# Will this change to a Trainium2 kernel pass its check?

The kernel runs 3 model parts in a row (gpt2xl, stablelm, starcoder3) on the 8 cores of one Trainium2 chip. It is written with Tile and Bass and kept as a source tree under src/, which a build step joins into one file. The check builds it, runs it in the instruction-level simulator with the race detector on, and compares the outputs with a reference. The source before the change passes.

## The change

~~~diff
--- a/src/common/gemm.py
+++ b/src/common/gemm.py
@@ -13,11 +13,13 @@
         if t.tensor.name not in seen:
             seen.add(t.tensor.name)
             s.last(m.pe, t)
-def twins(m, s, rows, cols, bank, pairs, *ready):
+def twins(m, s, rows, cols, bank, pairs, *ready, late=(None, None)):
     parts = [bank.f32[a:a + rows, 0:cols] for a in (0, 64)]
     m.pe.wait(*ready, *bank.freed)
     n = len(pairs)
     for k, (lhsT, rhs) in enumerate(pairs):
+        if k == late[0]:
+            m.pe.wait(late[1])
         inst = m.nc.tensor.matmul(parts[k % 2], lhsT, rhs, start=k < 2, stop=k >= n - 2, tile_position=(0, 64 * (k % 2)))
     mark = m.pe.tick(inst)
     _listed(m, s, [bank], pairs)
--- a/src/gpt2xl/down.py
+++ b/src/gpt2xl/down.py
@@ -1,7 +1,7 @@
 from src.common import flip
 from src.gpt2xl import config as c
 def run(m, s, b, banks):
-    nc, at, hid = m.nc, 128 * (c.place(b) % 3), m.hid[c.place(b) // 3]
+    nc, at, hid, hid6 = m.nc, 128 * (c.place(b) % 3), m.hid[c.place(b) // 3], m.hid6[c.place(b) // 3]
     for n, (a, size) in enumerate(c.CHUNKS):
         m.pe.wait(*banks[n].freed)
         for f in range(6):
@@ -9,10 +9,10 @@
     marks = []
     for n, (a, size) in enumerate(c.CHUNKS):
         rows = slice(32 * n, 32 * n + 32)
-        marks.append(m.pe.tick(nc.tensor.matmul(banks[n].f32[:, 0:size], hid[rows, 6, at:at + 128], m.wdn6[rows, :], start=False, stop=True,
+        marks.append(m.pe.tick(nc.tensor.matmul(banks[n].f32[:, 0:size], hid6[rows, at:at + 128], m.wdn6[rows, :], start=False, stop=True,
                                                 tile_position=(32 * n, 0))))
         s.last(m.pe, banks[n].f32)
-    s.last(m.pe, hid, m.wdn, m.wdn6)
+    s.last(m.pe, hid, hid6, m.wdn, m.wdn6)
     for n, (a, size) in enumerate(c.CHUNKS):
         flip.copied(m, s, (m.dve, m.act)[n % 2], m.part[b][:, a:a + size], banks[n].f32[:, 0:size], marks[n], banks[n])
 
--- a/src/gpt2xl/plan.py
+++ b/src/gpt2xl/plan.py
@@ -19,7 +19,8 @@
     m.QT = [p(f"QT{h}", "G", 3072 * h, [128, c.SLOTS, c.HALF]) for h in range(2)]
     m.KTr = [p(f"KTr{h}", "G", 6144 + 3072 * h, [128, c.SLOTS, c.HALF]) for h in range(2)]
     m.V = p("V", "G", 12288, [128, c.BLOCKS, c.SLOTS, 65])
-    m.hid = [p(f"hid{h}", "G", 5376 * h, [128, c.FT, c.HALF]) for h in range(2)]
+    m.hid = [p(f"hid{h}", "G", 5376 * h, [128, 6, c.HALF]) for h in range(2)]
+    m.hid6 = [p(f"hid6{h}", "G", 5376 * h + 4608, [128, c.HALF]) for h in range(2)]
     m.y0 = p("y0own", "G", 10752, [96, c.D])
     m.xres = p("xres", "H", 0, [96, c.D], F32)
     m.wo = p("wo", "A", 0, [128, c.KT, c.D])
--- a/src/gpt2xl/up.py
+++ b/src/gpt2xl/up.py
@@ -13,10 +13,11 @@
         if after_first and not f:
             after_first(read)
         m.act.wait(read)
-        dst = m.hid[half][:, f, :].rearrange("p (b o a) -> p o b a", b=3, o=8)
+        hid = m.hid[half][:, f, :] if f < 6 else m.hid6[half]
+        dst = hid.rearrange("p (b o a) -> p o b a", b=3, o=8)
         mark = m.act.tick(nc.scalar.activation(dst, ps.rearrange("p (o b a) -> p o b a", o=8, b=3), ACT.Gelu_apprx_tanh,
                                                bias=m.cols1[:, 56 + f:57 + f]))
         bank.freed = (mark,)
-        s.last(m.act, bank.f32, m.hid[half], m.cols1)
+        s.last(m.act, bank.f32, hid, m.cols1)
     return read
 
--- a/src/schedule.py
+++ b/src/schedule.py
@@ -126,7 +126,6 @@
     with section(m, "finish2") as s:
         for n in range(2):
             down2.finish(m, s, n, m.bank[2 + 2 * n:4 + 2 * n])
-        warm.keep(m, s, m.bank[7], 6)
     down2.send(m, x)
     with section(m, "scores3") as s:
         past, new = m.bank[1:3], m.bank[3]
@@ -134,13 +133,10 @@
         views, marks = scores3.past_scores(m, s, rotary3.query(m, s, m.bank[0]), past)
         new_mark = scores3.new_scores(m, s, rotary3.key_columns(m, s, m.bank[4], turned), new)
         m.sp.wait(new_mark)
-        warm.keep(m, s, m.bank[7], 2)
     exchanges.store_y0(m, 1)
     with section(m, "values3") as s:
         mark = scores3.minus_max(m, s, views, marks, new_mark, new, past, m.bank[0])
-        warm.keep(m, s, m.bank[7], 2)
         marks = scores3.exponentials(m, s, views, mark, new, past)
-        warm.keep(m, s, m.bank[7], 4)
         values3.run(m, s, marks, m.bank[4], m.bank[5])
         warm.keep(m, s, m.bank[7], 12)
     values3.gather(m, x)
--- a/src/stablelm/down.py
+++ b/src/stablelm/down.py
@@ -4,15 +4,17 @@
 from src.stablelm import config as c
 ALU = mybir.AluOpType
 OWN = slice(64, 96)
+def units(m, f):
+    return m.hid2[f // 5][0:c.frows(f), f % 5, :]
 def chunk(m, s, n, bank):
     a = 512 * n
     ps = bank.f32[:, 0:512]
-    pairs = [(m.hid2[0:c.frows(f), f, 0:128], m.wd2[0:c.frows(f), f, a:a + 512]) for f in range(c.FT)]
+    pairs = [(units(m, f)[:, 0:128], m.wd2[0:c.frows(f), f, a:a + 512]) for f in range(c.FT)]
     mark = gemm.chain(m, s, ps, bank, pairs)
     flip.copied(m, s, (m.dve, m.act)[n % 2], m.part2[n // 2][:, a % 1024:a % 1024 + 512], ps, mark, bank)
 def short_chunks(m, s, n, banks):
     cols = [slice(1024 * n + 512 * g, 1024 * n + 512 * g + 512) for g in range(2)]
-    chains = [[(m.hid2[0:c.frows(f), f, 128:192], m.wd2[0:c.frows(f), f, cols[g]]) for f in range(c.FT)] for g in range(2)]
+    chains = [[(units(m, f)[:, 128:192], m.wd2[0:c.frows(f), f, cols[g]]) for f in range(c.FT)] for g in range(2)]
     outs, mark = gemm.beside(m, s, 64, 512, banks, chains)
     for g, line in enumerate((m.dve, m.act)):
         flip.copied(m, s, line, m.part2[2][0:64, cols[g]], outs[g], mark, banks[g])
--- a/src/stablelm/hidden.py
+++ b/src/stablelm/hidden.py
@@ -16,13 +16,13 @@
         pairs = [(w[:, k, cols], m.h1T[:, 0:12, 16 * k:16 * k + 16]) for k in range(c.KT)]
         out.append((bank.f32[:, 0:c.T], gemm.chain(m, s, bank.f32[:, 0:c.T], bank, pairs)))
     r, gate, up = (128, out[0][0], out[-1][0]) if f < 5 else (64, out[0][0][0:64, :], out[0][0][64:128, :])
-    tmp = m.silu[f % 2][0:r, :]
+    tmp, hid = m.silu[f % 2][0:r, :], m.hid2[f // 5]
     m.act.wait(out[0][1], *m.silu_free[f % 2])
     a = m.act.tick(nc.scalar.activation(tmp, gate, ACT.Silu))
     m.dve.wait(a, out[-1][1])
-    d = m.dve.tick(nc.vector.tensor_tensor(m.hid2[0:r, f, :], tmp, up, ALU.mult))
+    d = m.dve.tick(nc.vector.tensor_tensor(hid[0:r, f % 5, :], tmp, up, ALU.mult))
     banks[0].freed, banks[1].freed, m.silu_free[f % 2] = (a, d) if f == 5 else (a,), (d,), (d,)
     s.last(m.act, banks[0].f32, m.silu[f % 2])
-    s.last(m.dve, banks[f < 5].f32, m.silu[f % 2], m.hid2)
+    s.last(m.dve, banks[f < 5].f32, m.silu[f % 2], hid)
     return out[-1][1]
 
--- a/src/stablelm/plan.py
+++ b/src/stablelm/plan.py
@@ -11,7 +11,7 @@
     m.h1T = p("h1T", "B", 0, [128, 16, 256])
     m.gained = p("gained", "F", 0, [128, 2, 256], F32)
     m.part2 = [p(f"part2{n}", "B", 8448 + 2048 * n, [128, 1024]) for n in range(2)] + [p("part22", "B", 12544, [128, c.D])]
-    m.hid2 = p("hid2", "G", 0, [128, c.FT, c.T])
+    m.hid2 = [p(f"hid2{i}", "G", 1920 * i, [128, n, c.T]) for i, n in enumerate((5, 1))]
     m.silu = [p(f"silu{i}", "G", 2304 + 768 * i, [128, c.T], F32) for i in range(2)]
     m.recv2 = [p(f"recv2{j}", "F", 9600 + 4096 * j, [128, c.D]) for j in range(2)]
     m.y1 = p("y1own", "G", 4096, [96, c.D])
--- a/src/starcoder3/enter.py
+++ b/src/starcoder3/enter.py
@@ -32,10 +32,9 @@
     s.last(m.dve, m.x3, m.st3)
     return mark
 def centre(m, s, mark):
-    root, mark = norm.scales(m, s, m.mv3, c.EPS, norm.aggregate(m, s, m.st3, m.mv3, 4, mark, again=2))
-    ready = [norm.centred(m, s, line, m.xhat3[:, a:b], m.x3[:, a:b], m.mv3, one)
-             for line, a, b, one in ((m.dve, 0, 1408, root), (m.act, 1408, 2048, mark))]
-    m.pool.wait(*ready)
+    root, _ = norm.scales(m, s, m.mv3, c.EPS, norm.aggregate(m, s, m.st3, m.mv3, 4, mark, again=2), bias=False)
+    ready = norm.centred(m, s, m.dve, m.xhat3, m.x3[:, 0:2048], m.mv3, root)
+    m.pool.wait(ready)
     whole = m.pool.tick(m.nc.gpsimd.tensor_copy(m.x3[:, 2048:3072], m.x3[:, 0:1024]))
     s.last(m.pool, m.x3)
     m.stream.load(s, m.x3own, [(m.x3own, m.x3[:, bass.ds(m.pid * 384, 384)])], whole, reads=(m.x3,))
@@ -43,19 +42,20 @@
 def turn(m, s, ready, bank):
     nc = m.nc
     ps = bank.bf16[:, 0:384].rearrange("p (k t) -> p k t", k=16)
-    m.pe.wait(*ready, *bank.freed)
+    m.pe.wait(ready, *bank.freed)
     for k in range(16):
         inst = nc.tensor.transpose(ps[:, k, :], m.xhat3[:, 128 * k:128 * k + 128], m.ident[0:24, 0:24])
     m.dve.wait(m.pe.tick(inst))
     s.last(m.pe, m.xhat3, m.ident, bank.f32)
     marks = []
-    for k, n in ((0, 16), (16, 8)):
-        gain = m.cols2[:, 32 + k:32 + k + n].unsqueeze(2).to_broadcast([128, n, 24])
-        marks.append(m.dve.tick(nc.vector.tensor_tensor(m.gained3[:, k:k + n, :], ps[:, 0:n, :], gain, ALU.mult)))
-    bank.freed = (marks[-1],)
-    m.dve.wait(marks[-1])
-    bias = m.cols2[:, 56:80].unsqueeze(2).to_broadcast([128, 24, 24])
-    mark = m.dve.tick(nc.vector.tensor_tensor(m.h3T, m.gained3, bias, ALU.add))
-    s.last(m.dve, bank.f32, m.gained3, m.h3T, m.cols2)
-    return mark
+    for part, k, n in zip(m.h3T, (0, 16), (16, 8)):
+        gain, bias = (m.cols2[:, a + k:a + k + n].unsqueeze(2).to_broadcast([128, n, 24]) for a in (32, 56))
+        tmp = m.gained3[:, k:k + n, :]
+        mark = m.dve.tick(nc.vector.tensor_tensor(tmp, ps[:, 0:n, :], gain, ALU.mult))
+        m.dve.wait(mark)
+        marks.append(m.dve.tick(nc.vector.tensor_tensor(part, tmp, bias, ALU.add)))
+        s.last(m.dve, part)
+    bank.freed = (mark,)
+    s.last(m.dve, bank.f32, m.gained3, m.cols2)
+    return marks
 
--- a/src/starcoder3/plan.py
+++ b/src/starcoder3/plan.py
@@ -18,7 +18,7 @@
     m.q3low = p("q3low", "H", 0, [24, 448], F32)
     m.y3low = p("y3low", "H", 1792, [24, 384], F32)
     m.mixc = p("mixc", "D", 18432, [128, 24, 24])
-    m.h3T = p("h3T", "G", 8192, [128, c.KT, 24])
+    m.h3T = [p(f"h3T{i}", "G", 8192 + 768 * i, [128, n, 24]) for i, n in enumerate((16, 8))]
     m.q3 = p("q3", "B", 0, [24, 448], F32)
     m.q72 = p("q72", "B", 1792, [72, 128], F32)
     m.kn = p("kn", "B", 2304, [3, 256], F32)
--- a/src/starcoder3/project.py
+++ b/src/starcoder3/project.py
@@ -1,8 +1,8 @@
 from src.common import gemm
 from src.starcoder3 import config as c
 def run(m, s, ready, bank):
-    pairs = [(m.h3T[:, k, :], m.w3[:, k, :]) for k in range(c.KT)] + [(m.ident[0:24, 0:24], m.b3w)]
-    (low, high), mark = gemm.twins(m, s, 24, 448, bank, pairs, ready)
+    pairs = [(m.ident[0:24, 0:24], m.b3w)] + [(m.h3T[k // 16][:, k % 16, :], m.w3[:, k, :]) for k in range(c.KT)]
+    (low, high), mark = gemm.twins(m, s, 24, 448, bank, pairs, ready[0], late=(17, ready[1]))
     gemm.summed(m, s, m.q3, low, high, m.q3low, mark, bank)
 def scatter(m, x):
     x.scatter(m.q72, m.q3[:, 0:384].rearrange("t (h e) -> t h e", h=3), "R (S t) h e -> S (R t h) e")
~~~

## Review

The diff splits hid, hid2 and h3T into separate tiles, reorders the h3T product, and drops several warm.keep calls. Where is each of these names used across src?

~~~text
$ grep -rnE 'hid6|hid2|m\.hid\b|h3T|warm\.keep|twins\(|\.centred\(|norm\.scales|gained3|xhat3' src
src/starcoder3/output.py:11:    (low, high), mark = gemm.twins(m, s, 24, 384, bank, pairs, *marks)
src/starcoder3/project.py:4:    pairs = [(m.h3T[:, k, :], m.w3[:, k, :]) for k in range(c.KT)] + [(m.ident[0:24, 0:24], m.b3w)]
src/starcoder3/project.py:5:    (low, high), mark = gemm.twins(m, s, 24, 448, bank, pairs, ready)
src/starcoder3/plan.py:15:    m.xhat3 = p("xhat3", "D", 14336, [24, 2048])
src/starcoder3/plan.py:21:    m.h3T = p("h3T", "G", 8192, [128, c.KT, 24])
src/starcoder3/plan.py:44:    m.gained3 = p("gained3", "D", 4096, [128, c.KT, 24], F32)
src/starcoder3/enter.py:35:    root, mark = norm.scales(m, s, m.mv3, c.EPS, norm.aggregate(m, s, m.st3, m.mv3, 4, mark, again=2))
src/starcoder3/enter.py:36:    ready = [norm.centred(m, s, line, m.xhat3[:, a:b], m.x3[:, a:b], m.mv3, one)
src/starcoder3/enter.py:48:        inst = nc.tensor.transpose(ps[:, k, :], m.xhat3[:, 128 * k:128 * k + 128], m.ident[0:24, 0:24])
src/starcoder3/enter.py:50:    s.last(m.pe, m.xhat3, m.ident, bank.f32)
src/starcoder3/enter.py:54:        marks.append(m.dve.tick(nc.vector.tensor_tensor(m.gained3[:, k:k + n, :], ps[:, 0:n, :], gain, ALU.mult)))
src/starcoder3/enter.py:58:    mark = m.dve.tick(nc.vector.tensor_tensor(m.h3T, m.gained3, bias, ALU.add))
src/starcoder3/enter.py:59:    s.last(m.dve, bank.f32, m.gained3, m.h3T, m.cols2)
src/schedule.py:119:        warm.keep(m, s, m.bank[7], 8)
src/schedule.py:121:        warm.keep(m, s, m.bank[7], 6)
src/schedule.py:123:        warm.keep(m, s, m.bank[7], 5)
src/schedule.py:129:        warm.keep(m, s, m.bank[7], 6)
src/schedule.py:137:        warm.keep(m, s, m.bank[7], 2)
src/schedule.py:141:        warm.keep(m, s, m.bank[7], 2)
src/schedule.py:143:        warm.keep(m, s, m.bank[7], 4)
src/schedule.py:145:        warm.keep(m, s, m.bank[7], 12)
src/common/gemm.py:16:def twins(m, s, rows, cols, bank, pairs, *ready):
src/gpt2xl/norm1.py:5:    return norm.scales(m, s, mv, c.EPS, norm.stats(m, s, m.xt[b], c.CHUNKS, m.st[b % 2], mv, (loaded, mv_free)), bias=False)[0]
src/gpt2xl/norm1.py:7:    return norm.centred(m, s, m.dve, m.xhat[b % 3], m.xt[b], m.mv[b % 2], scaled, xhat_free)
src/gpt2xl/down.py:4:    nc, at, hid = m.nc, 128 * (c.place(b) % 3), m.hid[c.place(b) // 3]
src/gpt2xl/norm2.py:10:    root, mark = norm.scales(m, s, mv, c.EPS, mark)
src/gpt2xl/norm2.py:11:    ready = [norm.centred(m, s, line, m.xhat2[:, a:b], m.xres[:, a:b], mv, one)
src/gpt2xl/front.py:41:                    warm.keep(m, s, m.bank[7], 5)
src/gpt2xl/plan.py:22:    m.hid = [p(f"hid{h}", "G", 5376 * h, [128, c.FT, c.HALF]) for h in range(2)]
src/gpt2xl/up.py:16:        dst = m.hid[half][:, f, :].rearrange("p (b o a) -> p o b a", b=3, o=8)
src/gpt2xl/up.py:20:        s.last(m.act, bank.f32, m.hid[half], m.cols1)
src/stablelm/down.py:10:    pairs = [(m.hid2[0:c.frows(f), f, 0:128], m.wd2[0:c.frows(f), f, a:a + 512]) for f in range(c.FT)]
src/stablelm/down.py:15:    chains = [[(m.hid2[0:c.frows(f), f, 128:192], m.wd2[0:c.frows(f), f, cols[g]]) for f in range(c.FT)] for g in range(2)]
src/stablelm/plan.py:14:    m.hid2 = p("hid2", "G", 0, [128, c.FT, c.T])
src/stablelm/enter.py:15:    root, mark = norm.scales(m, s, mv, c.EPS, norm.aggregate(m, s, st, mv, 4, mark, again=1))
src/stablelm/enter.py:16:    return (norm.centred(m, s, m.dve, out[:, 0:1600], y, mv, root),
src/stablelm/enter.py:17:            norm.centred(m, s, m.act, out[:, 1600:2048], y[:, 0:448], mv, mark))
src/stablelm/hidden.py:23:    d = m.dve.tick(nc.vector.tensor_tensor(m.hid2[0:r, f, :], tmp, up, ALU.mult))
src/stablelm/hidden.py:26:    s.last(m.dve, banks[f < 5].f32, m.silu[f % 2], m.hid2)
~~~

The grep listed warm.keep at schedule lines 119 to 145. What do the later sections do, what stands between finish2 and the h3T product, and where does each enter, turn and project call lie?

~~~text
$ cat -n src/schedule.py | sed -n '80,159p'
80	    enter3.gather_residual(m, x)
81	    exchanges.send_y0(m, x, 0)
82	    block(m, x, 4, high)
83	    exchanges.store_y0(m, 0)
84	    block(m, x, 5, low)
85	def stablelm_up(m, x):
86	    with section(m, "hidden_a") as s:
87	        for f in range(3):
88	            hidden2.run(m, s, f, m.bank[4 + 2 * (f % 2):6 + 2 * (f % 2)])
89	    with section(m, "finish_b") as s:
90	        finish.run(m, s, (2, 3, 4, 5), m.bank[0:4], c1.CHUNKS)
91	    exchanges.send_y0(m, x, 1)
92	    with section(m, "hidden_b") as s:
93	        names = ((m.w3[:, :, 0:384], "w_q"), (m.w3[:, :, 384:416], "w_k"), (m.w3[:, :, 416:448], "w_v"))
94	        weights(m, s, [(t, "starcoder3_" + name) for t, name in names])
95	        wide = lambda name: m.ins["starcoder3_" + name][None, :].partition_broadcast(24)
96	        m.stream.load(s, m.b3w, [(m.b3w[:, a:a + n], wide(name)) for a, name, n in ((0, "b_q", 384), (384, "b_k", 32), (416, "b_v", 32))])
97	        m.stream.load(s, m.bo3w, [(m.bo3w, wide("b_o"))])
98	        for f in range(3, c2.FT):
99	            hidden2.run(m, s, f, m.bank[4 + 2 * (f % 2):6 + 2 * (f % 2)])
100	        down2.pad(m, s)
101	def stablelm_down(m, x):
102	    for n in range(4):
103	        with section(m, f"down2_{n}") as s:
104	            if not n:
105	                weights(m, s, [(m.wo3, "starcoder3_w_o")])
106	            down2.chunk(m, s, n, m.bank[n])
107	        if n % 2:
108	            enter3.gather_parts(m, x, n // 2)
109	    down2.scatter(m, x, 0)
110	    with section(m, "down2_4") as s:
111	        m.act.tick(m.nc.scalar.activation(m.warm, m.minus_half, mybir.ActivationFunctionType.Exp))
112	        s.last(m.act, m.warm, m.minus_half)
113	        for n in range(2):
114	            down2.short_chunks(m, s, n, m.bank[4 + 2 * n:6 + 2 * n])
115	    down2.scatter(m, x, 1)
116	def starcoder3(m, x):
117	    stablelm_down(m, x)
118	    with section(m, "project3") as s:
119	        warm.keep(m, s, m.bank[7], 8)
120	        ready = enter3.centre(m, s, enter3.rows(m, s, m.bank[0:4]))
121	        warm.keep(m, s, m.bank[7], 6)
122	        h3 = enter3.turn(m, s, ready, m.bank[0])
123	        warm.keep(m, s, m.bank[7], 5)
124	        project3.run(m, s, h3, m.bank[1])
125	    project3.scatter(m, x)
126	    with section(m, "finish2") as s:
127	        for n in range(2):
128	            down2.finish(m, s, n, m.bank[2 + 2 * n:4 + 2 * n])
129	        warm.keep(m, s, m.bank[7], 6)
130	    down2.send(m, x)
131	    with section(m, "scores3") as s:
132	        past, new = m.bank[1:3], m.bank[3]
133	        turned = rotary3.key(m, s)
134	        views, marks = scores3.past_scores(m, s, rotary3.query(m, s, m.bank[0]), past)
135	        new_mark = scores3.new_scores(m, s, rotary3.key_columns(m, s, m.bank[4], turned), new)
136	        m.sp.wait(new_mark)
137	        warm.keep(m, s, m.bank[7], 2)
138	    exchanges.store_y0(m, 1)
139	    with section(m, "values3") as s:
140	        mark = scores3.minus_max(m, s, views, marks, new_mark, new, past, m.bank[0])
141	        warm.keep(m, s, m.bank[7], 2)
142	        marks = scores3.exponentials(m, s, views, mark, new, past)
143	        warm.keep(m, s, m.bank[7], 4)
144	        values3.run(m, s, marks, m.bank[4], m.bank[5])
145	        warm.keep(m, s, m.bank[7], 12)
146	    values3.gather(m, x)
147	    with section(m, "output3") as s:
148	        m.sp.wait(output3.run(m, s, m.bank[6]))
149	    down2.store(m)
150	    output3.send(m, x)
151	def phase(m, sems, outs, *stages):
152	    with exchange.opened(m, outs, sems) as cc:
153	        x = exchange.Phase(m, cc)
154	        for stage in stages:
155	            stage(m, x)
156	        assert x.used == sems
157	def run(m):
158	    prologue(m)
159	    front.run(m)
~~~

The schedule places project3 between warm.keep calls and finish2 after it. Among the hazards to decide are bank sharing, the late wait in twins, slot release of the split tiles, and the removed warm.keep. What do gemm's helpers wait on and free?

~~~text
$ cat -n src/common/gemm.py | sed -n '1,60p'
1	from concourse import mybir
2	def chain(m, s, out, bank, pairs, *ready):
3	    m.pe.wait(*ready, *bank.freed)
4	    n = len(pairs)
5	    for k, (lhsT, rhs) in enumerate(pairs):
6	        inst = m.nc.tensor.matmul(out, lhsT, rhs, start=k == 0, stop=k == n - 1)
7	    mark = m.pe.tick(inst)
8	    _listed(m, s, [bank], pairs)
9	    return mark
10	def _listed(m, s, banks, pairs):
11	    seen = set()
12	    for t in (*(bank.f32 for bank in banks), *(t for pair in pairs for t in pair)):
13	        if t.tensor.name not in seen:
14	            seen.add(t.tensor.name)
15	            s.last(m.pe, t)
16	def twins(m, s, rows, cols, bank, pairs, *ready):
17	    parts = [bank.f32[a:a + rows, 0:cols] for a in (0, 64)]
18	    m.pe.wait(*ready, *bank.freed)
19	    n = len(pairs)
20	    for k, (lhsT, rhs) in enumerate(pairs):
21	        inst = m.nc.tensor.matmul(parts[k % 2], lhsT, rhs, start=k < 2, stop=k >= n - 2, tile_position=(0, 64 * (k % 2)))
22	    mark = m.pe.tick(inst)
23	    _listed(m, s, [bank], pairs)
24	    return parts, mark
25	def beside(m, s, rows, cols, banks, chains, *ready):
26	    outs = [bank.f32[a:a + rows, 0:cols] for bank, a in zip(banks, (0, 64))]
27	    m.pe.wait(*ready, *banks[0].freed, *banks[1].freed)
28	    n = len(chains[0])
29	    for k in range(n):
30	        for g in range(2):
31	            lhsT, rhs = chains[g][k]
32	            inst = m.nc.tensor.matmul(outs[g][:, 0:rhs.shape[-1]], lhsT, rhs, start=k == 0, stop=k == n - 1, tile_position=(0, 64 * g))
33	    mark = m.pe.tick(inst)
34	    _listed(m, s, banks, [*chains[0], *chains[1]])
35	    return outs, mark
36	def summed(m, s, out, low, high, tmp, mark, bank):
37	    m.act.wait(mark)
38	    a = m.act.tick(m.nc.scalar.copy(tmp, low))
39	    m.dve.wait(a)
40	    d = m.dve.tick(m.nc.vector.tensor_tensor(out, tmp, high, mybir.AluOpType.add))
41	    bank.freed = (a, d)
42	    s.last(m.act, tmp, bank.f32)
43	    s.last(m.dve, out, tmp, bank.f32)
~~~

The schedule showed enter3.centre feeding enter3.turn and then project3.run in section project3. Who writes x3, xhat3, gained3 and h3T before the change, and what does each wait on?

~~~text
$ cat -n src/starcoder3/enter.py | sed -n '1,62p'
1	from concourse import bass, mybir
2	from src.common import norm
3	from src.common.consts import rows_of
4	from src.starcoder3 import config as c
5	ALU = mybir.AluOpType
6	def gather_parts(m, x, n):
7	    x.gather(m.p16[n], m.part2[n][1:33:2, :], "R p n -> S (R p) n")
8	    x.gather(m.p8[n], m.part2[n][33:49:2, :], "R p n -> S (R p) n")
9	def gather_residual(m, x):
10	    x.gather(m.y0odd, m.y0[65:80:2, :], "R p n -> S (R p) n")
11	def rows(m, s, banks):
12	    nc, one, odd = m.nc, m.ident[0:24, 0:24], m.y0odd[0:24, :]
13	    for n in range(2):
14	        outs = [bank.f32[a:a + 24, :] for bank, a in zip(banks[2 * n:2 * n + 2], (0, 64))]
15	        m.pe.wait(*banks[2 * n].freed, *banks[2 * n + 1].freed)
16	        for k, (lhsT, t) in enumerate(((rows_of(m, 0, 24), m.p16[n]), (m.pick8, m.p8[n]))):
17	            for g in range(2):
18	                nc.tensor.matmul(outs[g], lhsT, t[:, 512 * g:512 * g + 512], start=not k, stop=False, tile_position=(0, 64 * g))
19	        for g in range(2):
20	            a = 1024 * n + 512 * g
21	            cut, at = min(512, 1600 - a), (0, 64 * g)
22	            if cut < 512:
23	                nc.tensor.matmul(outs[g][:, cut:512], one, odd[:, 0:512 - cut], start=False, stop=False, tile_position=at)
24	            inst = nc.tensor.matmul(outs[g][:, 0:cut], one, odd[:, a:a + cut], start=False, stop=True, tile_position=at)
25	            m.act.wait(m.pe.tick(inst))
26	            mark = m.act.tick(nc.scalar.copy(m.x3[:, a:a + 512], outs[g]))
27	            banks[2 * n + g].freed = (mark,)
28	            m.dve.wait(mark)
29	            mark = m.dve.tick(nc.vector.bn_stats(m.st3[:, 2 * n + g, :], m.x3[:, a:a + 512]))
30	        s.last(m.pe, m.pick, m.pick8, m.p16[n], m.p8[n], m.y0odd, m.ident, *(b.f32 for b in banks[2 * n:2 * n + 2]))
31	        s.last(m.act, m.x3, *(b.f32 for b in banks[2 * n:2 * n + 2]))
32	    s.last(m.dve, m.x3, m.st3)
33	    return mark
34	def centre(m, s, mark):
35	    root, mark = norm.scales(m, s, m.mv3, c.EPS, norm.aggregate(m, s, m.st3, m.mv3, 4, mark, again=2))
36	    ready = [norm.centred(m, s, line, m.xhat3[:, a:b], m.x3[:, a:b], m.mv3, one)
37	             for line, a, b, one in ((m.dve, 0, 1408, root), (m.act, 1408, 2048, mark))]
38	    m.pool.wait(*ready)
39	    whole = m.pool.tick(m.nc.gpsimd.tensor_copy(m.x3[:, 2048:3072], m.x3[:, 0:1024]))
40	    s.last(m.pool, m.x3)
41	    m.stream.load(s, m.x3own, [(m.x3own, m.x3[:, bass.ds(m.pid * 384, 384)])], whole, reads=(m.x3,))
42	    return ready
43	def turn(m, s, ready, bank):
44	    nc = m.nc
45	    ps = bank.bf16[:, 0:384].rearrange("p (k t) -> p k t", k=16)
46	    m.pe.wait(*ready, *bank.freed)
47	    for k in range(16):
48	        inst = nc.tensor.transpose(ps[:, k, :], m.xhat3[:, 128 * k:128 * k + 128], m.ident[0:24, 0:24])
49	    m.dve.wait(m.pe.tick(inst))
50	    s.last(m.pe, m.xhat3, m.ident, bank.f32)
51	    marks = []
52	    for k, n in ((0, 16), (16, 8)):
53	        gain = m.cols2[:, 32 + k:32 + k + n].unsqueeze(2).to_broadcast([128, n, 24])
54	        marks.append(m.dve.tick(nc.vector.tensor_tensor(m.gained3[:, k:k + n, :], ps[:, 0:n, :], gain, ALU.mult)))
55	    bank.freed = (marks[-1],)
56	    m.dve.wait(marks[-1])
57	    bias = m.cols2[:, 56:80].unsqueeze(2).to_broadcast([128, 24, 24])
58	    mark = m.dve.tick(nc.vector.tensor_tensor(m.h3T, m.gained3, bias, ALU.add))
59	    s.last(m.dve, bank.f32, m.gained3, m.h3T, m.cols2)
60	    return mark
~~~

The grep placed h3T at G offset 8192 and gained3 at D 4096. Which other tiles lie in arenas G, D, B and H of the third model part, and at which offsets?

~~~text
$ cat -n src/starcoder3/plan.py | sed -n '1,60p'
1	from src.common.arena import F32
2	from src.starcoder3 import config as c
3	def place(m):
4	    p = m.arena.place
5	    m.KT3 = p("KT3", "A", 24576, [128, c.PAIRS, c.NJ, 128])
6	    m.Kn = p("Kn", "E", 0, [128, c.PAIRS, c.NJ, 128])
7	    m.V3 = p("V3", "E", 0, [128, c.PAIRS, c.NJ, 128])
8	    m.y0odd = p("y0odd", "B", 16896, [64, 1600])
9	    m.w3 = p("w3", "B", 20800, [128, c.KT, 448])
10	    m.wo3 = p("wo3", "C", 0, [128, c.KT, 384])
11	    m.p16 = [p(f"p16{n}", "D", 2048 * n, [128, 1024]) for n in range(2)]
12	    m.p8 = [p(f"p8{n}", "D", 4096 + 2048 * n, [64, 1024]) for n in range(2)]
13	    m.y2 = p("y2", "E", 0, [24, 8, 384])
14	    m.x3 = p("x3", "D", 8192, [24, c.D])
15	    m.xhat3 = p("xhat3", "D", 14336, [24, 2048])
16	    m.y3 = p("y3", "D", 0, [24, 384])
17	    m.x3own = p("x3own", "D", 1024, [24, 384])
18	    m.q3low = p("q3low", "H", 0, [24, 448], F32)
19	    m.y3low = p("y3low", "H", 1792, [24, 384], F32)
20	    m.mixc = p("mixc", "D", 18432, [128, 24, 24])
21	    m.h3T = p("h3T", "G", 8192, [128, c.KT, 24])
22	    m.q3 = p("q3", "B", 0, [24, 448], F32)
23	    m.q72 = p("q72", "B", 1792, [72, 128], F32)
24	    m.kn = p("kn", "B", 2304, [3, 256], F32)
25	    m.vn = p("vn", "B", 3328, [3, 256], F32)
26	    m.vnb = p("vnb", "B", 4352, [3, 256])
27	    m.turn = [p(f"turn{i}", "B", 4864 + 512 * i, [72, 128], F32) for i in range(2)]
28	    m.turn += [p(f"turn{i}", "D", i * 1024, [3, 256], F32) for i in (2, 3)]
29	    m.qr = p("qr", "B", 5888, [72, 128])
30	    m.kr = p("kr", "B", 6144, [3, 256])
31	    m.qT3 = p("qT3", "B", 6656, [128, 72])
32	    m.kT3 = p("kT3", "B", 6816, [128, 2, 3])
33	    m.mx3 = [p(f"mx3{i}", "B", 6848 + 160 * i, [128, 72]) for i in range(3)]
34	    m.snb = p("snb", "B", 7328, [3, 72])
35	    m.diag = p("diag", "B", 7488, [72, 72])
36	    m.neg72 = p("neg72", "B", 7648, [72, 1], F32)
37	    m.bo3w = p("bo3w", "B", 7680, [24, 384])
38	    m.P3 = p("P3", "G", 0, [128, c.NJ, c.NS])
39	    m.pnew = p("pnew", "G", 1600, [3, 72])
40	    m.mixT3 = p("mixT3", "G", 1792, [128, 72])
41	    m.rs = p("rs", "G", 1984, [128, 72], F32)
42	    m.mixall = p("mixall", "G", 2304, [128, 8, 72])
43	    m.b3w = p("b3w", "F", 17792, [24, 448])
44	    m.gained3 = p("gained3", "D", 4096, [128, c.KT, 24], F32)
45	    m.mv3 = p("mv3", "K", 2272, [24, 4], F32)
46	    m.cosb = p("cosb", "K", 3040, [72, 64])
47	    m.sinb = p("sinb", "K", 3168, [72, 64])
48	    m.ss = p("ss", "K", 3296, [72, 2, 64], F32)
49	    m.st3 = p("st3", "K", 1952, [24, 6, 6], F32)
50	    m.pick8 = p("pick8", "K", 3808, [64, 24])
51	    m.mask3 = p("mask3", "K", 3872, [3, 2, 3, 12])
~~~

The grep and the schedule named warm.keep, norm.scales and section without their bodies. Which files and functions are defined in src/common, so that the waits of lines can be read?

~~~text
$ grep -rnE '^ *(def|class) ' src/common
src/common/flip.py:4:def transposes(m, s, src, tiles, banks, split, *ready):
src/common/flip.py:21:def scaled(m, s, flipped, dst, gains, biases, *free, first=None):
src/common/flip.py:37:def copied(m, s, line, dst, ps, mark, bank, *free):
src/common/norm.py:4:def stats(m, s, src, chunks, st, mv, ready, again=0):
src/common/norm.py:10:def aggregate(m, s, st, mv, n, mark, again=0):
src/common/norm.py:18:def scales(m, s, mv, eps, mark, bias=True):
src/common/norm.py:29:def centred(m, s, line, out, src, mv, *ready):
src/common/warm.py:1:def keep(m, s, bank, n, *ready):
src/common/arena.py:16:class Bank:
src/common/arena.py:17:    def __init__(self, nc, n):
src/common/arena.py:21:class Arena:
src/common/arena.py:22:    def __init__(self, nc):
src/common/arena.py:28:    def place(self, name, zone, at, shape, dtype=BF16):
src/common/gemm.py:2:def chain(m, s, out, bank, pairs, *ready):
src/common/gemm.py:10:def _listed(m, s, banks, pairs):
src/common/gemm.py:16:def twins(m, s, rows, cols, bank, pairs, *ready):
src/common/gemm.py:25:def beside(m, s, rows, cols, banks, chains, *ready):
src/common/gemm.py:36:def summed(m, s, out, low, high, tmp, mark, bank):
src/common/lines.py:2:class Line:
src/common/lines.py:3:    def __init__(self, m, name, engine, step=1):
src/common/lines.py:6:    def tick(self, inst):
src/common/lines.py:10:    def wait(self, *marks):
src/common/lines.py:16:    def mark(self):
src/common/lines.py:18:    def settle(self):
src/common/lines.py:20:class Section:
src/common/lines.py:21:    def __init__(self, m, serial):
src/common/lines.py:23:    def last(self, line, *tensors):
src/common/lines.py:27:    def fill(self, done):
src/common/lines.py:35:def section(m, name):
src/common/lines.py:43:def make(m):
src/common/stream.py:3:class Stream:
src/common/stream.py:4:    def __init__(self, m):
src/common/stream.py:8:    def load(self, s, dst, parts, *after, reads=(), by=None):
src/common/stream.py:18:def tiled(dst, src):
src/common/tables.py:2:def place(m):
src/common/consts.py:5:def make(m):
src/common/consts.py:17:def rows(queue, stage, vector, at, n):
src/common/consts.py:22:def columns(m, stage, cols, n, bank):
src/common/consts.py:26:def turned(m, s, stage, cols, at, n, bank, *ready):
src/common/consts.py:35:def pick(m, stage):
(48 lines in all)
~~~

The twins body waits once before its products and enter's lines 43 to 60 show the old wait chain. What do scales and centred write and wait on, with bias true and false?

~~~text
$ cat -n src/common/norm.py | sed -n '1,45p'
1	from concourse import mybir
2	ALU = mybir.AluOpType
3	ACT = mybir.ActivationFunctionType
4	def stats(m, s, src, chunks, st, mv, ready, again=0):
5	    nc, n = m.nc, len(chunks)
6	    m.dve.wait(*ready)
7	    for i, (a, size) in enumerate(chunks):
8	        mark = m.dve.tick(nc.vector.bn_stats(st[:, i, :], src[:, a:a + size]))
9	    return aggregate(m, s, st, mv, n, mark, again)
10	def aggregate(m, s, st, mv, n, mark, again=0):
11	    nc = m.nc
12	    m.dve.wait(mark)
13	    if again:
14	        m.dve.wait(m.dve.tick(nc.vector.tensor_copy(st[:, n:n + again, :], st[:, 0:again, :])))
15	    mark = m.dve.tick(nc.vector.bn_aggr(mv[:, 0:2], st[:, 0:n + again, :]))
16	    s.last(m.dve, st, mv)
17	    return mark
18	def scales(m, s, mv, eps, mark, bias=True):
19	    g, lo, n = m.nc.gpsimd, mv.start_partition(), mv.shape[0]
20	    m.dve.wait(mark)
21	    m.pool.wait(m.dve.tick(m.nc.vector.tensor_scalar(mv[:, 1:2], mv[:, 1:2], eps, None, ALU.add)))
22	    root = m.pool.tick(g.tensor_tensor(mv[:, 2:3], mv[:, 1:2], m.minus_half[lo:lo + n, :], ALU.pow))
23	    s.last(m.dve, mv)
24	    if bias:
25	        m.pool.wait(root)
26	        mark = m.pool.tick(g.tensor_scalar(mv[:, 3:4], mv[:, 0:1], mv[:, 2:3], -1.0, ALU.mult, ALU.mult))
27	    s.last(m.pool, mv, m.minus_half)
28	    return root, mark
29	def centred(m, s, line, out, src, mv, *ready):
30	    line.wait(*ready)
31	    if line is m.act:
32	        inst = m.nc.scalar.activation(out, src, ACT.Identity, bias=mv[:, 3:4], scale=mv[:, 2:3])
33	    else:
34	        inst = m.nc.vector.tensor_scalar(out, src, mv[:, 0:1], mv[:, 2:3], ALU.subtract, ALU.mult)
35	    mark = line.tick(inst)
36	    s.last(line, out, src, mv)
37	    return mark
~~~

The common grep located Line, Section and section. How do marks, waits, last and fill set the semaphores and tile releases, so that the split tiles and a late wait can be judged?

~~~text
$ cat -n src/common/lines.py | sed -n '1,60p'
1	from contextlib import contextmanager
2	class Line:
3	    def __init__(self, m, name, engine, step=1):
4	        self.name, self.e, self.sem, self.step = name, engine, m.tc.alloc_semaphore("line_" + name), step
5	        self.n, self.seen, self.part = 0, {}, None
6	    def tick(self, inst):
7	        inst.then_inc(self.sem, self.step)
8	        self.n += self.step
9	        return self, self.n, self.part
10	    def wait(self, *marks):
11	        for mark in marks:
12	            if mark is None or mark[2] != self.part or self.seen.get(mark[0].name, 0) >= mark[1]:
13	                continue
14	            self.seen[mark[0].name] = mark[1]
15	            self.e.wait_ge(mark[0].sem, mark[1])
16	    def mark(self):
17	        return self, self.n, self.part
18	    def settle(self):
19	        self.wait(self.mark())
20	class Section:
21	    def __init__(self, m, serial):
22	        self.m, self.ends, self.serial = m, {}, serial
23	    def last(self, line, *tensors):
24	        for t in tensors:
25	            name = t.tensor.name
26	            self.ends.setdefault(name, [self.m.arena.whole[name], {}])[1][line.name] = (line, line.n)
27	    def fill(self, done):
28	        for t, by in self.ends.values():
29	            for line, n in by.values():
30	                done.setdefault((line.sem, n), []).append(t)
31	        for line in self.m.lines:
32	            if line.n:
33	                done.setdefault((line.sem, line.n), [])
34	@contextmanager
35	def section(m, name):
36	    done, s = {}, Section(m, m.sections)
37	    m.sections += 1
38	    for line in m.lines:
39	        line.n, line.seen, line.part = 0, {}, s.serial
40	    with m.tc.tile_critical(name=name, done=done):
41	        yield s
42	        s.fill(done)
43	def make(m):
44	    nc = m.nc
45	    m.sections = 0
46	    m.pe, m.act, m.dve, m.pool, m.sp = (
47	        Line(m, n, e) for n, e in (("pe", nc.tensor), ("act", nc.scalar), ("dve", nc.vector), ("pool", nc.gpsimd), ("sp", nc.sync)))
48	    m.lines = [m.pe, m.act, m.dve, m.pool, m.sp]
~~~

The common grep located warm.keep at line 1. What does it wait on and does any later wait or bank.freed depend on its marks, as four of its calls are removed?

~~~text
$ cat -n src/common/warm.py | sed -n '1,20p'
1	def keep(m, s, bank, n, *ready):
2	    m.pe.wait(*ready, *bank.freed)
3	    rhs = m.zeros.unsqueeze(1).to_broadcast([128, 8, 64])
4	    for _ in range(n):
5	        inst = m.nc.tensor.matmul(bank.f32, m.ident, rhs, start=True, stop=True)
6	    m.pe.tick(inst)
7	    s.last(m.pe, m.ident, m.zeros, bank.f32)
~~~

keep waits on ready and bank.freed, issues n products into the bank, ticks pe and lists its tensors with s.last, and sets no freed. The 24 row bias product now comes first in twins. How does output.py, the second user of twins in the first grep, order its pairs and marks, and does it pass the new late argument safely by default?

~~~text
$ cat -n src/starcoder3/output.py | sed -n '1,30p'
1	from src.common import gemm
2	from src.starcoder3 import config as c
3	def run(m, s, bank):
4	    v, marks = m.nc.vector, []
5	    for g in range(2):
6	        src = m.mixall.rearrange("p c (g t x) -> p g x c t", g=2, t=3)[:, g]
7	        marks.append(m.dve.tick(v.tensor_copy(m.mixc[:, 12 * g:12 * g + 12, :].rearrange("p x (c t) -> p x c t", c=8), src)))
8	    s.last(m.dve, m.mixall, m.mixc)
9	    one = m.ident[0:24, 0:24]
10	    pairs = [(one, m.x3own), (one, m.bo3w)] + [(m.mixc[:, h, :], m.wo3[:, h, :]) for h in range(24)]
11	    (low, high), mark = gemm.twins(m, s, 24, 384, bank, pairs, *marks)
12	    gemm.summed(m, s, m.y3, low, high, m.y3low, mark, bank)
13	    return marks[0]
14	def send(m, x):
15	    x.gather(m.y2, m.y3, "R t n -> S t R n")
16	    m.nc.sync.dma_start(m.outs[2], m.y2.rearrange("t r n -> t (r n)"))
~~~

Output.py line 10 already starts twins with two 24 row identity products. The constants FT, KT, T and HALF were used in tile shapes without their values being printed. Which values do the three config files give, so that parts of 6 plus 1, 5 plus 1 and 16 plus 8 fit?

~~~text
$ grep -rnE '^ *(FT|KT|T|HALF|D|NJ|NS|FF|DIN|CHUNKS|.*KT.*=|.*FT.*=|.*HALF.*=)|def frows|def place\(b|return (128|64)' src
src/starcoder3/config.py:1:T, D, DIN = 24, 3072, 2048
src/starcoder3/config.py:2:KT = 24
src/starcoder3/config.py:5:NS = 72
src/starcoder3/plan.py:5:    m.KT3 = p("KT3", "A", 24576, [128, c.PAIRS, c.NJ, 128])
src/common/arena.py:9:    D=129_856,
src/build.py:3:The modules import each other as usual, by full path: "from src.common.arena import place", "from src.common import arena".
src/build.py:4:The walk starts at src/main.py. In the joined file each module's top-level names get the module's path as a prefix, so two
src/gpt2xl/config.py:1:T, D, HD, SLOTS = 768, 1600, 64, 4
src/gpt2xl/config.py:2:BLOCKS, HALF = 6, 384
src/gpt2xl/config.py:3:KT = 13
src/gpt2xl/config.py:6:FF = 800
src/gpt2xl/config.py:7:FT = 7
src/gpt2xl/config.py:8:CHUNKS = [(n * 400, 400) for n in range(4)]
src/gpt2xl/config.py:11:def place(b):
src/gpt2xl/config.py:15:def frows(f):
src/gpt2xl/plan.py:20:    m.KTr = [p(f"KTr{h}", "G", 6144 + 3072 * h, [128, c.SLOTS, c.HALF]) for h in range(2)]
src/gpt2xl/scores.py:19:        inst = nc.tensor.matmul(bank.f32[:, 0:n], m.QT[half][:, slot, 128 * i:128 * i + 128], m.KTr[kh][:, slot, 0:n], start=True, stop=not last)
src/gpt2xl/scores.py:56:                                m.QT[half][:, slot, lo:c.HALF], start=True, stop=d < 0)
src/gpt2xl/scores.py:60:        mark = m.act.tick(nc.scalar.activation(PT[:, j, lo:c.HALF], bank.f32[:, lo:c.HALF], ACT.Exp, scale=0.125))
src/stablelm/config.py:1:T, D, DIN = 192, 2048, 1600
src/stablelm/config.py:2:KT = 16
src/stablelm/config.py:3:FF = 704
src/stablelm/config.py:4:FT = 6
src/stablelm/config.py:6:CHUNKS = [(n * 512, 512) for n in range(4)]
src/stablelm/config.py:8:def frows(f):
~~~

FT is 7 and 6, KT 24, T 192. Left unread: the body of exchange handshakes, rotary.py, flip.copied, and the simulator's row tile rule. Does the check pass on the changed kernel?

## Verdict

1. The change splits hid, hid2 and h3T, moves the bias product first, waits late for h3T's second part, centres on DVE alone and drops four keeps.
2. Bytes: hid takes 6*384*2 = 4608, hid6 starts there; hid2 takes 5*192*2 = 1920, the next part starts there; h3T takes 16*24*2 = 768, the next part starts there. No part overlaps its neighbour. Each new tile is listed by s.last.
3. Late wait: pairs[17] is product 16, the first from h3T1. ready[1] follows DVE's second add, which waits on DVE alone, so no cycle. bank.freed is the second mult, the last reader of ps.
4. Centring: DVE waited on each act copy in rows, act on PE; pool waits on DVE, so x3, p16 under x3own and gained3 over p8 stay ordered. Column 3 of mv3 is not read by the DVE form.
5. twins: start at k<2 and stop at k>=23 still cover both halves; output.py line 10 also starts with 24 row products.
6. keep sets no freed and returns no mark, so sp.wait(new_mark) stays safe.
7. The weightiest risk is step 3, which closes. Exchange handshakes were not read; likely unaffected.

Forecast: passes.

## The check

~~~text
tile_stack_gpt2xl_stablelm_starcoder3.py: 43 modules, 1518 lines
Relative error of output 0 in the simulator: 3.959e-03
Relative error of output 1 in the simulator: 5.572e-03
Relative error of output 2 in the simulator: 6.179e-03
1 passed
~~~

## What the pass rests on

The changed kernel passed, with output 2 at a relative error of 6.179e-03. The safety of the split product rests on PE's wait ahead of product 16, pairs[17]. Does the check report a race on h3T1 when only the late argument in project.py is taken away?

The late wait in twins holds PE before pairs[17], the first product that reads h3T1, until DVE's second bias add has written it. ready[0] covers only the add into h3T0, and Tile adds no waits between the instructions of a section's body. Without the late argument PE passes ready[0] and goes on through the products that read h3T1 while nothing orders them behind DVE's second multiply and add. The race detector should then name h3T1, with DVE's add as the writer and PE's product as the reader.

~~~diff
--- a/src/starcoder3/project.py
+++ b/src/starcoder3/project.py
@@ -2,7 +2,7 @@
 from src.starcoder3 import config as c
 def run(m, s, ready, bank):
     pairs = [(m.ident[0:24, 0:24], m.b3w)] + [(m.h3T[k // 16][:, k % 16, :], m.w3[:, k, :]) for k in range(c.KT)]
-    (low, high), mark = gemm.twins(m, s, 24, 448, bank, pairs, ready[0], late=(17, ready[1]))
+    (low, high), mark = gemm.twins(m, s, 24, 448, bank, pairs, ready[0])
     gemm.summed(m, s, m.q3, low, high, m.q3low, mark, bank)
 def scatter(m, x):
     x.scatter(m.q72, m.q3[:, 0:384].rearrange("t (h e) -> t h e", h=3), "R (S t) h e -> S (R t h) e")
~~~

Likely a data race: the build should succeed and the run should stop with RaceCondition on h3T1 between DVE's second add and PE's product; an uninitialized or conflicting read of h3T1 is the less likely form.

~~~text
tile_stack_gpt2xl_stablelm_starcoder3.py: 43 modules, 1518 lines
E   concourse.bass_interp.WorkerRaceCondition: Worker process crashed during simulation: 1 (exit code 1), 2 (exit code 1), 3 (exit code 1), 4 (exit code 1), 5 (exit code 1), 6 (exit code 1), 7 (exit code 1), 8 (exit code 1)
E   Worker 1 raised bass_rust.RaceCondition: Single-core race (core 0)
E   READ(timed_kernel/h3T1_214) without proper synchronization with prior op WRITE(timed_kernel/h3T1_214) which is DVE instruction #232, but this READ is only synchronized with DVE instructions through #230.
E   Prior Instruction I-4050 : DVE TensorTensor wait:S[line_dve]>=193 out=[dt.bfloat16@timed_kernel/h3T1_214_set:[[192, 128], [1, 192]]] in=[dt.float32@timed_kernel/gained3_241_set+384:[[576, 128], [1, 192]], dt.float32@timed_kernel/cols2_99_set+72:[[80, 128], [1, 8], [0, 24]]] op=AluOpType.add  update:S[line_dve]++1 layer=timed_kernel
E   Current Instruction I-4075 :  PE Matmult out=[dt.float32@bank1_set+32768:[[512, 24], [1, 448]]] in=[dt.bfloat16@timed_kernel/w3_199_set+7168:[[10752, 128], [1, 448]], dt.bfloat16@timed_kernel/h3T1_214_set:[[192, 128], [1, 24]]] start_tensor_calc=False stop_tensor_calc=False tile_size=(128, 32) tile_position=(0, 64)  layer=timed_kernel
E   Prior WRITE AP: PhysicalAccessPattern(ap=[[192, 128], [1, 192]], offset=0, dtype=dt.bfloat16, dynamic_ap_info=None, memref='timed_kernel/h3T1_214', memsetref='timed_kernel/h3T1_214_set', shape_register=None, bass_ap=None)
E   Current READ AP: PhysicalAccessPattern(ap=[[192, 128], [1, 24]], offset=0, dtype=dt.bfloat16, dynamic_ap_info=None, memref='timed_kernel/h3T1_214', memsetref='timed_kernel/h3T1_214_set', shape_register=None, bass_ap=None)
E   Shadow view of prior WRITE:1975
E   Shadow view of current READ:2003
E   Prior Instruction Traceback:
E     File "test_sim_stack_gpt2xl_stablelm_starcoder3.py", line 1161, in test_tile_stack_gpt2xl_stablelm_starcoder3
E       _rtest()
E     File "test_sim_stack_gpt2xl_stablelm_starcoder3.py", line 867, in test_tile_stack_gpt2xl_stablelm_starcoder3
E       _ret = tile_stack_gpt2xl_stablelm_starcoder3_kernel(tc, ins, outs)
E     File "src/main.py:30, in tile_stack_gpt2xl_stablelm_starcoder3_kernel
E       schedule__run(m)
E     File "src/schedule.py:165, in schedule__run
E       schedule__phase(m, 13, [*m.p16, *m.p8, *m.recv2, m.q72, m.kn, m.vn, m.mixall, m.y1all, m.y2], schedule__starcoder3)
E     File "src/schedule.py:151, in schedule__phase
E       stage(m, x)
E     File "src/schedule.py:122, in schedule__starcoder3
E       h3 = starcoder3_enter__turn(m, s, ready, m.bank[0])
E     File "src/starcoder3/enter.py:56, in starcoder3_enter__turn
E       marks.append(m.dve.tick(nc.vector.tensor_tensor(part, tmp, bias, starcoder3_enter__ALU.add)))
E   Current Instruction Traceback:
E     File "test_sim_stack_gpt2xl_stablelm_starcoder3.py", line 1161, in test_tile_stack_gpt2xl_stablelm_starcoder3
E       _rtest()
E     File "test_sim_stack_gpt2xl_stablelm_starcoder3.py", line 867, in test_tile_stack_gpt2xl_stablelm_starcoder3
E       _ret = tile_stack_gpt2xl_stablelm_starcoder3_kernel(tc, ins, outs)
E     File "src/main.py:30, in tile_stack_gpt2xl_stablelm_starcoder3_kernel
E       schedule__run(m)
E     File "src/schedule.py:165, in schedule__run
E       schedule__phase(m, 13, [*m.p16, *m.p8, *m.recv2, m.q72, m.kn, m.vn, m.mixall, m.y1all, m.y2], schedule__starcoder3)
E     File "src/schedule.py:151, in schedule__phase
E       stage(m, x)
E     File "src/schedule.py:124, in schedule__starcoder3
E       starcoder3_project__run(m, s, h3, m.bank[1])
E     File "src/starcoder3/project.py:5, in starcoder3_project__run
E       (low, high), mark = common_gemm__twins(m, s, 24, 448, bank, pairs, ready[0])
E     File "src/common/gemm.py:23, in common_gemm__twins
E       inst = m.nc.tensor.matmul(parts[k % 2], lhsT, rhs, start=k < 2, stop=k >= n - 2, tile_position=(0, 64 * (k % 2)))
E   caused by RuntimeError: in instruction I-4075: OpDebugInfo(OpDebugInfoData { op_name: None, tensorizer_id: None, filename: Some("tile_stack_gpt2xl_stablelm_starcoder3.py"), lineno: Some(429), bass_funcname: Some("common_gemm__twins"), kernel_name: Some("test_tile_stack_gpt2xl_stablelm_starcoder3:timed_kernel"), 
E   (The other workers' errors are in this exception's `raised`, and on stderr.)
1 failed
~~~

## Why

In src/starcoder3/enter.py, turn now writes h3T as two tiles and returns the line_dve mark of each DVE add. project.py passes both marks to twins in gemm.py, the second as late=(17, ready[1]), so PE waits for it just before pairs[17], the first product that reads h3T1. The changed kernel passed. With the late argument alone removed, worker 1 raised RaceCondition: PE's read of h3T1 was synchronized with DVE only through instruction #230, while the add that wrote h3T1 was #232. The runs do not isolate the other parts of the change.

In both passing versions, a PE wait on the mark of each DVE add into h3T stood ahead of the first product reading what that add wrote; without that wait for h3T1, the run failed.

Read before the verdict: src/schedule.py:80-159, src/common/gemm.py:1-60, src/starcoder3/enter.py:1-62, src/starcoder3/plan.py:1-60, src/common/norm.py:1-45, src/common/lines.py:1-60, src/common/warm.py:1-20, src/starcoder3/output.py:1-30.
